# Will this change to a Trainium2 kernel pass its check?

The kernel runs 3 model parts in a row (ditl, mixerb, mamba370) on the 8 cores of one Trainium2 chip. It is written with Tile and Bass and kept as a source tree under src/, which a build step joins into one file. The check builds it, runs it in the instruction-level simulator with the race detector on, and compares the outputs with a reference. The source before the change passes.

## The change

~~~diff
--- a/src/ditl/attention.py
+++ b/src/ditl/attention.py
@@ -11,6 +11,7 @@
     sb, pe, act, dve = prog.sb, prog.pe, prog.act, prog.dve
     with prog.section("attention") as sec:
         a = Attention(prog, sec)
+        warm = lambda n: idle.keep_warm(prog, sec, S_BANKS[0], n)
         a.scores(0, 1, 2)
         v = [qkv.values(prog, sec, 0)]
         a.scores(3)
@@ -23,37 +24,34 @@
         a.exponentials(1)
         v.append(qkv.values(prog, sec, 3))
         a.ready = qkv.copy_values(prog, 1, v[3])
-        a.exped[2] = mod.rest(prog, sec, a.exped[2])
+        a.scores(4)
         a.values(0)
         a.values(1)
         a.scale("b")
+        a.exped[2] = mod.rest(prog, sec, a.exped[2])
+        a.turn("b")
+        a.scores(5)
         a.lent = own.turn(prog, sec, a.filled[1])
-        a.turn("b")
-        a.scores(4, 5, 6, 7)
+        a.scores(6, 7)
         a.rows(2)
+        warm(1)
+        a.rows(3, dve)
         a.exponentials(2)
-        a.rows(3, dve)
-        idle.keep_warm(prog, sec, S_BANKS[0], 1)
         a.exponentials(3)
+        warm(1)
+        a.values(2)
+        a.values(3)
+        a.scale("a")
+        a.turn("a")
         queries = [a.queries(g) for g in range(4)]
         sec.hold(pe, *queries, *prog.both("kz"), sb("val"), sb("ident"), sb("neg_max"), *prog.both("probT"), sb("mixed"))
         sec.hold(act, *queries, *prog.both("probT"), *prog.banks.pairs)
         sec.hold(dve, sb("stat2"), sb("neg_max"), sb("val"), sb("mixed"), sb("qz_a1"), *prog.banks.pairs)
-def attend_rest(prog):
-    sb = prog.sb
-    with prog.section("attention_a") as sec:
-        a = Attention(prog, sec)
-        a.values(2)
-        a.values(3)
-        a.scale("a")
-        a.turn("a")
-        sec.hold(prog.pe, sb("val"), sb("ident"), *prog.both("probT"), sb("mixed"))
-        sec.hold(prog.dve, sb("stat2"), sb("mixed"), prog.banks.pair(O_BANKS[0] // 2))
 class Attention:
     def __init__(self, prog, sec):
         self.prog, self.sec = prog, sec
         self.max, self.filled, self.exped, self.valued = {}, {}, {}, {}
-        self.ready, self.tiles = None, 0
+        self.tiles = 0
     def queries(self, group):
         return self.prog.sb(f"qz_{'ba'[group // 2]}{group % 2}")
     def scores(self, *units):
@@ -92,7 +90,7 @@
     def values(self, group):
         prog, nc, sb, pe, head = self.prog, self.prog.nc, self.prog.sb, self.prog.pe, group % 2
         prob = sb(f"probT_{head}")
-        pe.after(self.exped.get(2 * group + 1), self.ready)
+        pe.after(self.exped[2 * group + 1], self.ready, self.sent if group == 2 else None)
         for i in range(2):
             out = prog.banks.f32(O_BANKS[i])[:, head * 66 : head * 66 + 65]
             for kt in range(4):
@@ -113,5 +111,6 @@
         for i in range(2):
             inst = nc.tensor.transpose(out[:, i, :], sb("mixed")[:, i, :], sb("ident")[:])
         dve.after(pe.up(inst))
-        self.sec.free(dve.up(nc.vector.tensor_copy(dest[:].rearrange("p (b r) t -> p b (r t)", b=2), out)), dest)
+        self.sent = dve.up(nc.vector.tensor_copy(dest[:].rearrange("p (b r) t -> p b (r t)", b=2), out))
+        self.sec.free(self.sent, dest)
 
--- a/src/ditl/loads.py
+++ b/src/ditl/loads.py
@@ -23,7 +23,7 @@
     down = ins["ditl_w_down"]
     mats = [matrix(sb(n), m, run=1024) for n, m in (("w_o", ins["ditl_w_o"][:, :]), ("w_up", ins["ditl_w_up"][:, :]),
                                                     ("w_dn_0", down[0:256, :]), ("w_dn_1", down[256:512, :]))]
-    return [(mod, parts)] + mats
+    return [(mod, parts)] + mats[:2], mats[2:]
 def sliced(prog):
     sb, ins, pid = prog.sb, prog.ins, prog.rank["pool"]
     own = [(sb("xo")[32 * i : 32 * i + 32, :], ins["ditl_x"][bass.ds(pid * 32 + 256 * i, 32), :]) for i in range(2)]
--- a/src/ditl/plan.py
+++ b/src/ditl/plan.py
@@ -11,15 +11,14 @@
 def attend(prog):
     attention.attend(prog)
     prog.exchange.gather("mod_b", prog.sb("mod_mine_b"))
-    prog.exchange.scatter("mix_b", prog.sb("mixT_b"))
+    for half in "ba":
+        prog.exchange.scatter("mix_" + half, prog.sb("mixT_" + half))
     mod.add_rest(prog)
     own.biases(prog)
 def project(prog):
     exchange, sb = prog.exchange, prog.sb
     proj.first(prog)
     exchange.gather("h2_b", sb("h2_b"))
-    attention.attend_rest(prog)
-    exchange.scatter("mix_a", sb("mixT_a"))
     proj.second(prog)
     for name in ("root_b", "h2_a", "root_a"):
         exchange.gather(name, sb(name))
--- a/src/ditl/proj.py
+++ b/src/ditl/proj.py
@@ -20,9 +20,9 @@
 def second(prog):
     sb, pe, dve = prog.sb, prog.pe, prog.dve
     with prog.section("proj_a") as sec:
+        done = attend_out(prog, sec, "a")
         rooted = deviation(prog, sec, sb("root_b"), range(FT), EPS, SQUARE_BANK)
         fold.scale(prog, sec)
-        done = attend_out(prog, sec, "a")
         rounded = residual(prog, sec, "a", done)
         fold.bias(prog, sec)
         centered = center(prog, sec, sb("h2_a"), sb("x1h_a"), SUM_BANK, rounded)
--- a/src/schedule.py
+++ b/src/schedule.py
@@ -62,7 +62,7 @@
         exchange.settle("sp", ["w_in", "w_om", "cd1", "cu1", "td1", "vec_b"])
         mamba.finish(prog)
 def load_ditl(prog):
-    prog.stream.run("loads_ditl", ditl_loads.rest(prog), after=prog.sb("mod_all_a"))
+    prog.stream.run("loads_ditl", ditl_loads.rest(prog)[0], after=prog.sb("mod_all_a"))
 def load_own(prog):
     vec = prog.sb("vec_b")
     prog.read_rank("pool")
@@ -71,7 +71,7 @@
 def load_down(prog):
     vec = prog.sb("vec_b")
     vectors = vector_rows(vec, mixerb_loads.vectors(prog.ins)) + mamba_loads.vectors(prog, vec)
-    loads = [(vec, vectors)] + mixerb_loads.rows(prog) + mixerb_loads.block(prog, 0, run=1024)[0:3]
+    loads = ditl_loads.rest(prog)[1] + [(vec, vectors)] + mixerb_loads.rows(prog) + mixerb_loads.block(prog, 0, run=1024)[0:3]
     prog.stream.run("loads_down", loads, after=prog.sb("h2_all_b"))
 def load_later(prog):
     loads = mixerb_loads.block(prog, 0)[3:] + mamba_loads.heads(prog) + mixerb_loads.block(prog, 1)[0:3]
~~~

## Review

The diff moves attend_rest of src/ditl/attention.py into attend and puts two keep_warm runs on S_BANKS[0] in place of one. What do the full lines of the file show of the waits on banks, on probT, on mixed, and of the value self.sent for group 2?

~~~text
$ cat -n src/ditl/attention.py | sed -n '1,80p'
1	from concourse import mybir
2	from src.common import idle
3	from src.ditl import mod, own, qkv
4	from src.ditl.config import HALF, ROW_AT
5	ALU, ACTF, BF16 = mybir.AluOpType, mybir.ActivationFunctionType, mybir.dt.bfloat16
6	X = mybir.AxisListType.X
7	UNITS = [(qt, head) for half in (1, 0) for head in (0, 1) for qt in (2 * half, 2 * half + 1)]
8	S_BANKS, ST_BANKS, O_BANKS = (0, 1, 2), (3, 4, 5), (6, 7)
9	TURN_AT = 512
10	def attend(prog):
11	    sb, pe, act, dve = prog.sb, prog.pe, prog.act, prog.dve
12	    with prog.section("attention") as sec:
13	        a = Attention(prog, sec)
14	        a.scores(0, 1, 2)
15	        v = [qkv.values(prog, sec, 0)]
16	        a.scores(3)
17	        a.rows(0)
18	        v.append(qkv.values(prog, sec, 1))
19	        a.exponentials(0)
20	        a.rows(1)
21	        v.append(qkv.values(prog, sec, 2))
22	        qkv.copy_values(prog, 0, v[1])
23	        a.exponentials(1)
24	        v.append(qkv.values(prog, sec, 3))
25	        a.ready = qkv.copy_values(prog, 1, v[3])
26	        a.exped[2] = mod.rest(prog, sec, a.exped[2])
27	        a.values(0)
28	        a.values(1)
29	        a.scale("b")
30	        a.lent = own.turn(prog, sec, a.filled[1])
31	        a.turn("b")
32	        a.scores(4, 5, 6, 7)
33	        a.rows(2)
34	        a.exponentials(2)
35	        a.rows(3, dve)
36	        idle.keep_warm(prog, sec, S_BANKS[0], 1)
37	        a.exponentials(3)
38	        queries = [a.queries(g) for g in range(4)]
39	        sec.hold(pe, *queries, *prog.both("kz"), sb("val"), sb("ident"), sb("neg_max"), *prog.both("probT"), sb("mixed"))
40	        sec.hold(act, *queries, *prog.both("probT"), *prog.banks.pairs)
41	        sec.hold(dve, sb("stat2"), sb("neg_max"), sb("val"), sb("mixed"), sb("qz_a1"), *prog.banks.pairs)
42	def attend_rest(prog):
43	    sb = prog.sb
44	    with prog.section("attention_a") as sec:
45	        a = Attention(prog, sec)
46	        a.values(2)
47	        a.values(3)
48	        a.scale("a")
49	        a.turn("a")
50	        sec.hold(prog.pe, sb("val"), sb("ident"), *prog.both("probT"), sb("mixed"))
51	        sec.hold(prog.dve, sb("stat2"), sb("mixed"), prog.banks.pair(O_BANKS[0] // 2))
52	class Attention:
53	    def __init__(self, prog, sec):
54	        self.prog, self.sec = prog, sec
55	        self.max, self.filled, self.exped, self.valued = {}, {}, {}, {}
56	        self.ready, self.tiles = None, 0
57	    def queries(self, group):
58	        return self.prog.sb(f"qz_{'ba'[group // 2]}{group % 2}")
59	    def scores(self, *units):
60	        prog, nc, sb, pe, dve = self.prog, self.prog.nc, self.prog.sb, self.prog.pe, self.prog.dve
61	        for u in units:
62	            (qt, head), out = UNITS[u], prog.banks.f32(S_BANKS[u % 3])
63	            pe.after(self.max.get(u - 3), self.filled.get((u - 3) // 2), self.lent if u == 6 else None)
64	            m = pe.up(nc.tensor.matmul(out, self.queries(u // 2)[:, qt % 2 * 128 : (qt % 2 + 1) * 128], sb(f"kz_{head}")[:], start=True, stop=True))
65	            dve.after(m)
66	            self.max[u] = dve.up(nc.vector.tensor_reduce(sb("neg_max")[:, u : u + 1], out, X, ALU.max, negate=True))
67	    def rows(self, group, lane=None):
68	        prog, nc, sb, pe, lane = self.prog, self.prog.nc, self.prog.sb, self.prog.pe, lane or self.prog.act
69	        at, bank = ROW_AT[group % 2], prog.banks.f32(S_BANKS[(2 * group + 1) % 3])
70	        pe.after(self.max[2 * group + 1])
71	        for i in range(2):
72	            u = 2 * group + i
73	            inst = nc.tensor.matmul(bank[at : at + 1, i * 128 : (i + 1) * 128], sb("neg_max")[:, u : u + 1], sb("ident")[:], start=True, stop=True)
74	        lane.after(pe.up(inst))
75	        dst, src = self.queries(group)[at : at + 1, :], bank[at : at + 1, 0:HALF]
76	        self.filled[group] = lane.up(nc.scalar.copy(dst, src) if lane is prog.act else nc.vector.tensor_copy(dst, src))
77	    def exponentials(self, group):
78	        prog, nc, sb, pe, act, head = self.prog, self.prog.nc, self.prog.sb, self.prog.pe, self.prog.act, group % 2
79	        prob = sb(f"probT_{head}")
80	        pe.after(self.filled[group])
~~~

Lines 57-76 show that scores writes bank u % 3 after max[u-3] and filled[(u-3)//2], with lent only at u == 6, and that rows copies out of the score bank. The rest of self.sent was not in them. What do the later methods wait on for probT, the output banks and mixed?

~~~text
$ cat -n src/ditl/attention.py | sed -n '77,120p'
77	    def exponentials(self, group):
78	        prog, nc, sb, pe, act, head = self.prog, self.prog.nc, self.prog.sb, self.prog.pe, self.prog.act, group % 2
79	        prob = sb(f"probT_{head}")
80	        pe.after(self.filled[group])
81	        for pair in range(2):
82	            n = self.tiles
83	            self.tiles += 1
84	            out = prog.banks.f32(ST_BANKS[n % 3])
85	            pe.after(self.exped.get(n - 3))
86	            for i in range(2):
87	                kt = 2 * pair + i
88	                inst = nc.tensor.matmul(out[:, i * HALF : (i + 1) * HALF], sb(f"kz_{head}")[:, kt * 128 : (kt + 1) * 128], self.queries(group)[:],
89	                                        start=True, stop=True)
90	            act.after(pe.up(inst), self.valued.get(group - 2))
91	            self.exped[n] = act.up(nc.scalar.activation(prob[:, 2 * pair : 2 * pair + 2, :].rearrange("p k q -> p (k q)"), out, ACTF.Exp))
92	    def values(self, group):
93	        prog, nc, sb, pe, head = self.prog, self.prog.nc, self.prog.sb, self.prog.pe, group % 2
94	        prob = sb(f"probT_{head}")
95	        pe.after(self.exped.get(2 * group + 1), self.ready)
96	        for i in range(2):
97	            out = prog.banks.f32(O_BANKS[i])[:, head * 66 : head * 66 + 65]
98	            for kt in range(4):
99	                inst = nc.tensor.matmul(out, prob[:, kt, i * 128 : (i + 1) * 128], sb("val")[:, kt, head, 0:65], start=kt == 0, stop=kt == 3)
100	        self.valued[group] = pe.up(inst)
101	    def scale(self, half):
102	        prog, nc, sb, dve = self.prog, self.prog.nc, self.prog.sb, self.prog.dve
103	        out = prog.banks.wide(O_BANKS[0] // 2, 132).rearrange("p b (h e) -> p b h e", h=2)
104	        inv = sb("stat2")[:].rearrange("p (b h) -> p b h", b=2)
105	        dve.after(self.valued[1 if half == "b" else 3])
106	        dve.after(dve.up(nc.vector.reciprocal(inv, out[:, :, :, 64])))
107	        self.scaled = dve.up(nc.vector.tensor_tensor(sb("mixed")[:].rearrange("p b (h e) -> p b h e", h=2), out[:, :, :, 0:64],
108	                                                     inv.unsqueeze(3).to_broadcast([128, 2, 2, 64]), ALU.mult))
109	    def turn(self, half):
110	        prog, nc, sb, pe, dve = self.prog, self.prog.nc, self.prog.sb, self.prog.pe, self.prog.dve
111	        dest, out = sb("mixT_" + half), prog.banks.pair(O_BANKS[0] // 2)[:].bitcast(BF16).rearrange("p (b c) -> p b c", b=2)[:, :, TURN_AT : TURN_AT + 128]
112	        pe.after(self.scaled)
113	        for i in range(2):
114	            inst = nc.tensor.transpose(out[:, i, :], sb("mixed")[:, i, :], sb("ident")[:])
115	        dve.after(pe.up(inst))
116	        self.sec.free(dve.up(nc.vector.tensor_copy(dest[:].rearrange("p (b r) t -> p b (r t)", b=2), out)), dest)
~~~

Lines 92-116 show probT, output banks and mixed waiting on exped, valued and scaled. Moved warm(1) follows rows(2), which at line 70 waits for max[5], while unit 6 lies in bank 0 until max[6]. Hazards so far: that overwrite, the loan of bank 0, mod.rest's bank, the hold on new users. Where do keep_warm and its bank come from?

~~~text
$ grep -rnE 'keep_warm|S_BANKS|\.lent|attend_rest' src
src/ditl/norm1.py:25:        idle.keep_warm(prog, sec, WARM_BANK, 6)
src/ditl/norm1.py:33:                idle.keep_warm(prog, sec, WARM_BANK, 3)
src/ditl/proj.py:15:        idle.keep_warm(prog, sec, WARM_BANK, 1)
src/ditl/proj.py:31:        idle.keep_warm(prog, sec, WARM_BANK, 2)
src/ditl/proj.py:33:        idle.keep_warm(prog, sec, WARM_BANK, 6)
src/ditl/plan.py:21:    attention.attend_rest(prog)
src/ditl/attention.py:8:S_BANKS, ST_BANKS, O_BANKS = (0, 1, 2), (3, 4, 5), (6, 7)
src/ditl/attention.py:30:        a.lent = own.turn(prog, sec, a.filled[1])
src/ditl/attention.py:36:        idle.keep_warm(prog, sec, S_BANKS[0], 1)
src/ditl/attention.py:42:def attend_rest(prog):
src/ditl/attention.py:62:            (qt, head), out = UNITS[u], prog.banks.f32(S_BANKS[u % 3])
src/ditl/attention.py:63:            pe.after(self.max.get(u - 3), self.filled.get((u - 3) // 2), self.lent if u == 6 else None)
src/ditl/attention.py:69:        at, bank = ROW_AT[group % 2], prog.banks.f32(S_BANKS[(2 * group + 1) % 3])
src/ditl/qkv.py:31:        idle.keep_warm(prog, sec, WARM_BANK, 2)
src/mixerb/sums.py:20:            idle.keep_warm(prog, sec, WARM_BANK, 2)
src/mixerb/sums.py:23:            idle.keep_warm(prog, sec, WARM_BANK, 2)
src/common/idle.py:4:def keep_warm(prog, sec, bank, n):
src/mamba370/plan.py:12:        idle.keep_warm(prog, sec, GATE_BANK, 7)
src/mamba370/out.py:27:        idle.keep_warm(prog, sec, ROW_BANKS[1], 2)
~~~

Line 36 runs idle.keep_warm, imported at line 2 from src/common. What does that function write, at which columns, and does it wait for a reader of the bank?

~~~text
$ cat -n src/common/idle.py | sed -n '1,40p'
1	SETS = {"silu": "silu_and_others", "exp": "natural_log_exp_and_others", "gelu": "gelu_apprx_tanh_and_others"}
2	def table(prog, name):
3	    prog.nc.scalar.preload_act_table_set(SETS[name])
4	def keep_warm(prog, sec, bank, n):
5	    for _ in range(n):
6	        inst = prog.nc.tensor.matmul(prog.banks.f32(bank), prog.sb("zeros")[:, 0:128], prog.sb("zeros")[:], start=True, stop=True)
7	    sec.free(prog.pe.up(inst), prog.sb("zeros"), prog.banks.pair(bank // 2))
~~~

keep_warm is at src/common/idle.py:4-7: it writes the bank with a PE matmul and calls no after itself. Whether PE reaches it only after max[6] depends on the wait helpers. Where are after, up, free and hold, called in attention.py, defined?

~~~text
$ grep -rnE 'def (after|up|free|hold|section|f32|pair|pairs|wide|run|scatter|gather|settle)\b|^class ' src
src/ditl/attention.py:52:class Attention:
src/ditl/ffn.py:11:def up(prog, half):
src/mixerb/channel_mix.py:6:def run(prog, sec, block, mixed):
src/mixerb/channel_mix.py:11:    def up(m):
src/schedule.py:14:def run(tc, ins, outs):
src/common/arena.py:16:class Arena:
src/common/banks.py:4:class Banks:
src/common/banks.py:7:    def pair(self, i):
src/common/banks.py:9:    def f32(self, bank):
src/common/banks.py:13:    def wide(self, i, cols):
src/common/stream.py:2:class Queue:
src/common/stream.py:8:class Stream:
src/common/stream.py:13:    def run(self, name, loads, queue="sp", after=None):
src/common/lanes.py:2:class Lane:
src/common/lanes.py:6:    def up(self, inst):
src/common/lanes.py:10:    def after(self, *marks):
src/common/lanes.py:14:class Section:
src/common/lanes.py:23:    def free(self, mark, *tensors):
src/common/lanes.py:25:    def hold(self, lane, *tensors):
src/common/exchange.py:12:class Exchange:
src/common/exchange.py:25:    def gather(self, name, mine):
src/common/exchange.py:28:    def scatter(self, name, mine):
src/common/exchange.py:37:    def settle(self, queue, loaded):
src/common/program.py:9:class Program:
src/common/program.py:20:    def section(self, name):
src/mamba370/plan.py:7:def run(prog):
src/build.py:43:class Module:
~~~

The grep places Lane and Section in src/common/lanes.py:2-25. keep_warm has no explicit wait, so does up or after add one, and does free or hold order a write within the section?

~~~text
$ cat -n src/common/lanes.py | sed -n '1,50p'
1	ENGINES = ("pe", "act", "dve", "pool")
2	class Lane:
3	    def __init__(self, tc, name, engine):
4	        self.name, self.eng, self.n = name, engine, 0
5	        self.sem = tc.alloc_semaphore("lane_" + name)
6	    def up(self, inst):
7	        inst.then_inc(self.sem, 1)
8	        self.n += 1
9	        return (self, self.n)
10	    def after(self, *marks):
11	        for m in marks:
12	            if m is not None:
13	                self.eng.wait_ge(m[0].sem, m[1])
14	class Section:
15	    def __init__(self, prog, name):
16	        self.prog, self.name, self.done, self.held = prog, name, {}, []
17	    def __enter__(self):
18	        for lane in self.prog.lanes:
19	            lane.n = 0
20	        self.guard = self.prog.tc.tile_critical(name=self.name, done=self.done)
21	        self.guard.__enter__()
22	        return self
23	    def free(self, mark, *tensors):
24	        self.done.setdefault((mark[0].sem, mark[1]), []).extend(t[:] for t in tensors)
25	    def hold(self, lane, *tensors):
26	        self.held.append((lane, tensors))
27	    def loaded(self, sem, count, *tensors):
28	        self.done.setdefault((sem, count), []).extend(t[:] for t in tensors)
29	    def __exit__(self, kind, value, trace):
30	        if kind is None:
31	            for lane, tensors in [h for h in self.held if h[0].n]:
32	                self.free((lane, lane.n), *tensors)
33	            for lane in self.prog.lanes:
34	                if lane.n:
35	                    self.done.setdefault((lane.sem, lane.n), [])
36	        return self.guard.__exit__(kind, value, trace)
37	def make_lanes(tc):
38	    nc = tc.nc
39	    return [Lane(tc, n, e) for n, e in zip(ENGINES, (nc.tensor, nc.scalar, nc.vector, nc.gpsimd))]
~~~

From the same grep: Banks is in src/common/banks.py:4-13. Does f32(bank) give the whole of one bank, in the same memory for unit 6 and keep_warm?

~~~text
$ cat -n src/common/banks.py | sed -n '1,30p'
1	from concourse import mybir
2	F32, BF16 = mybir.dt.float32, mybir.dt.bfloat16
3	WORDS = 512
4	class Banks:
5	    def __init__(self, nc):
6	        self.pairs = [nc.alloc_psum_tensor(f"pair{i}", [128, 2 * WORDS], F32) for i in range(4)]
7	    def pair(self, i):
8	        return self.pairs[i]
9	    def f32(self, bank):
10	        return self.pairs[bank // 2][:, bank % 2 * WORDS : (bank % 2 + 1) * WORDS]
11	    def b16(self, bank):
12	        return self.f32(bank).bitcast(BF16)
13	    def wide(self, i, cols):
14	        return self.pairs[i][:].rearrange("p (b c) -> p b c", b=2)[:, :, :cols]
~~~

attend calls own.turn(prog, sec, a.filled[1]) and mod.rest, both reordered. Which bank and engines does own.turn use, and does its returned mark cover the read of unit 6?

~~~text
$ cat -n src/ditl/own.py | sed -n '1,50p'
1	from concourse import mybir
2	from src.ditl.mod import view
3	from src.ditl.config import B_DN, FT, GATE2, SHIFT2
4	ALU = mybir.AluOpType
5	BANK = 0
6	def turn(prog, sec, free):
7	    nc, sb, pe, act = prog.nc, prog.sb, prog.pe, prog.act
8	    xo, xoT, bank = sb("xo"), sb("xoT"), prog.banks.b16(BANK)
9	    pe.after(free)
10	    for ft in range(FT):
11	        inst = nc.tensor.transpose(bank[:, ft * 64 : (ft + 1) * 64], xo[:, ft * 128 : (ft + 1) * 128], sb("ident")[0:64, 0:64])
12	    m = pe.up(inst)
13	    sec.free(m, xo)
14	    act.after(m)
15	    copied = act.up(nc.scalar.copy(xoT[:].rearrange("p f t -> p (f t)"), bank[:, 0:512]))
16	    sec.free(copied, xoT)
17	    return copied
18	def biases(prog):
19	    nc, sb, pool = prog.nc, prog.sb, prog.pool
20	    mod, col, gated = view(prog), sb("col_a"), sb("gated")
21	    with prog.section("own_biases") as sec:
22	        nc.gpsimd.tensor_copy(sb("shift2")[:], mod[:, SHIFT2, :])
23	        m = pool.up(nc.gpsimd.tensor_tensor(gated[:], mod[:, GATE2, :], col[:, B_DN : B_DN + 8], ALU.mult))
24	        sec.free(m, sb("mod"), col, gated, sb("shift2"))
~~~

mod.rest takes a.exped[2] and now stands after scale("b"), with its bank still unknown. Which banks and waits does src/ditl/mod.py name?

~~~text
$ grep -rnE 'def |BANK|banks|after\(|\.up\(|section|hold|free' src/ditl/mod.py
4:BANK, COND_BANK = 6, 4
5:REST_BANK = 5
7:def project(prog, sec):
9:    w, cond, mine, ps = sb("w_mod_a"), sb("cond"), sb("mod_mine_a"), prog.banks.f32(BANK)
11:    row, col = sb("cond_in"), prog.banks.f32(COND_BANK)[:, 0:1]
12:    m = pe.up(nc.tensor.matmul(col, row[:], sb("ones_row")[0:1, 0:1], start=True, stop=True))
13:    sec.free(m, row, sb("ones_row"))
14:    act.after(m)
15:    m = act.up(nc.scalar.activation(cond[:], col, mybir.ActivationFunctionType.Silu))
16:    sec.free(m, prog.banks.pair(COND_BANK // 2))
17:    pe.after(m)
20:    m = pe.up(inst)
21:    sec.free(m, w, cond)
22:    act.after(m)
23:    m = act.up(nc.scalar.copy(mine[:], ps[:, 0 : mine.shape[1]]))
24:    sec.free(m, mine, prog.banks.pair(BANK // 2))
26:def rest(prog, sec, free):
28:    prog.pe.after(free)
29:    w, cond, mine, ps = sb("w_mod_b"), sb("cond"), sb("mod_mine_b"), prog.banks.f32(REST_BANK)
32:    m = prog.pe.up(inst)
33:    sec.free(m, w, cond)
34:    prog.act.after(m)
35:    m = prog.act.up(nc.scalar.copy(mine[:], ps[:, 0 : mine.shape[1]]))
36:    sec.free(m, mine)
38:def add_up(prog, sec, part):
42:    dve.after(dve.up(nc.vector.tensor_reduce(out, every[:].rearrange("p r g -> p g r"), X, ALU.add)))
43:    m = dve.up(nc.vector.tensor_tensor(out, out, sb("col_m")[:, first : first + every.shape[2]], ALU.add))
44:    sec.free(m, every, sb("col_m"), sb("mod"))
46:def first(prog):
47:    with prog.section("mod_a") as sec:
49:def add_rest(prog):
50:    with prog.section("mod_sum") as sec:
52:def add_ones(prog):
54:    with prog.section("mod_ones") as sec:
56:            m = pool.up(nc.gpsimd.tensor_scalar(col[:, 8 * c : 8 * c + 8], col[:, 8 * c : 8 * c + 8], 1.0, None, ALU.add))
57:        sec.free(m, col)
58:def view(prog):
~~~

Lane.after emits just the waits it is given, up adds one increment, and Section.free fills release marks, so keep_warm waits for nothing in bank 0. REST_BANK is 5, guarded by the free mark; own.turn uses bank 0 and returns an act mark. What order do the split loads and load_down have in the schedule?

~~~text
$ cat -n src/schedule.py | sed -n '14,82p'
14	def run(tc, ins, outs):
15	    prog = Program(tc, ins, outs)
16	    with tc.manual_schedule(), prog.exchange.open() as handle:
17	        prog.exchange.attach(handle)
18	        sb, exchange = prog.sb, prog.exchange
19	        prog.stream.run("loads_vectors", ditl_loads.vectors(prog), "act")
20	        prog.stream.run("loads_first", ditl_loads.first(prog))
21	        consts.first(prog)
22	        qkv.frame(prog)
23	        ditl.modulate(prog)
24	        load_own(prog)
25	        load_ditl(prog)
26	        ditl.begin(prog)
27	        ditl.attend(prog)
28	        ditl.project(prog)
29	        consts.later(prog)
30	        load_down(prog)
31	        ditl.feed_forward(prog)
32	        exchange.let_pass("y0_all_b")
33	        exchange.gather("y0_rest", sb("y0_b")[:, 6:8, :])
34	        load_later(prog)
35	        gains.spread(prog, 0)
36	        fold.scale(prog, 0)
37	        fold.add_up(prog, 0)
38	        mixer.mix(prog, 0, sb("y0_all_b"))
39	        mamba_setup.diagonals(prog)
40	        ffn.down(prog, "a", 0)
41	        gains.spread(prog, 1)
42	        mixer.add(prog, 0, "x2", sb("y0_b")[:, 0:6, :], sb("x2_own"))
43	        load_last(prog)
44	        fold.scale(prog, 1)
45	        ffn.down(prog, "a", 1)
46	        fold.add_up(prog, 1)
47	        exchange.let_pass("x2_all")
48	        exchange.scatter_parts("part_a")
49	        mixer.mix(prog, 1, sb("x2_all"))
50	        idle.table(prog, "exp")
51	        mamba_setup.fold_gain(prog)
52	        finish.finish(prog, "a")
53	        mixer.add(prog, 1, "y1", sb("x2_own")[:], sb("y1"))
54	        mamba.share_stats(prog)
55	        exchange.let_pass("y1_all")
56	        exchange.gather("y0_a", sb("y0_a"))
57	        mamba_setup.join(prog)
58	        finish.store(prog, "b")
59	        mamba.run(prog)
60	        mixer_sums.store(prog)
61	        finish.store(prog, "a")
62	        exchange.settle("sp", ["w_in", "w_om", "cd1", "cu1", "td1", "vec_b"])
63	        mamba.finish(prog)
64	def load_ditl(prog):
65	    prog.stream.run("loads_ditl", ditl_loads.rest(prog), after=prog.sb("mod_all_a"))
66	def load_own(prog):
67	    vec = prog.sb("vec_b")
68	    prog.read_rank("pool")
69	    loads = ditl_loads.sliced(prog) + [(vec, mamba_loads.own_taps(prog, vec))] + mixerb_loads.own(prog)
70	    prog.stream.run("loads_own", loads, "pool")
71	def load_down(prog):
72	    vec = prog.sb("vec_b")
73	    vectors = vector_rows(vec, mixerb_loads.vectors(prog.ins)) + mamba_loads.vectors(prog, vec)
74	    loads = [(vec, vectors)] + mixerb_loads.rows(prog) + mixerb_loads.block(prog, 0, run=1024)[0:3]
75	    prog.stream.run("loads_down", loads, after=prog.sb("h2_all_b"))
76	def load_later(prog):
77	    loads = mixerb_loads.block(prog, 0)[3:] + mamba_loads.heads(prog) + mixerb_loads.block(prog, 1)[0:3]
78	    prog.stream.run("loads_later", loads, after=prog.sb("y0_all_b"))
79	def load_last(prog):
80	    prog.read_rank("sp")
81	    loads = mixerb_loads.block(prog, 1)[3:] + mamba_loads.all_of(prog) + mamba_loads.own_values(prog)
82	    prog.stream.run("loads_last", loads, after=prog.sb("x2_all"))
~~~

The diff moves w_dn_0 and w_dn_1 out of loads_ditl. Who places, loads and reads them, and does mixT_a share memory with another tile?

~~~text
$ grep -rnE 'w_dn|w_up"|mixT_|"mixed"|h2_all_b|load_down|qz_a1' src
src/ditl/plan.py:14:    prog.exchange.scatter("mix_b", prog.sb("mixT_b"))
src/ditl/plan.py:22:    exchange.scatter("mix_a", sb("mixT_a"))
src/ditl/fold.py:9:    w, scaled = sb("w_up"), sb("w_up2")
src/ditl/fold.py:20:    w, out, shift = sb("w_up"), prog.banks.f32(BANK)[:, 0:4], sb("shift2")
src/ditl/attention.py:39:        sec.hold(pe, *queries, *prog.both("kz"), sb("val"), sb("ident"), sb("neg_max"), *prog.both("probT"), sb("mixed"))
src/ditl/attention.py:41:        sec.hold(dve, sb("stat2"), sb("neg_max"), sb("val"), sb("mixed"), sb("qz_a1"), *prog.banks.pairs)
src/ditl/attention.py:50:        sec.hold(prog.pe, sb("val"), sb("ident"), *prog.both("probT"), sb("mixed"))
src/ditl/attention.py:51:        sec.hold(prog.dve, sb("stat2"), sb("mixed"), prog.banks.pair(O_BANKS[0] // 2))
src/ditl/attention.py:107:        self.scaled = dve.up(nc.vector.tensor_tensor(sb("mixed")[:].rearrange("p b (h e) -> p b h e", h=2), out[:, :, :, 0:64],
src/ditl/attention.py:111:        dest, out = sb("mixT_" + half), prog.banks.pair(O_BANKS[0] // 2)[:].bitcast(BF16).rearrange("p (b c) -> p b c", b=2)[:, :, TURN_AT : TURN_AT + 128]
src/ditl/attention.py:114:            inst = nc.tensor.transpose(out[:, i, :], sb("mixed")[:, i, :], sb("ident")[:])
src/ditl/ffn.py:29:    w = prog.both("w_dn")
src/ditl/loads.py:24:    mats = [matrix(sb(n), m, run=1024) for n, m in (("w_o", ins["ditl_w_o"][:, :]), ("w_up", ins["ditl_w_up"][:, :]),
src/ditl/loads.py:25:                                                    ("w_dn_0", down[0:256, :]), ("w_dn_1", down[256:512, :]))]
src/ditl/loads.py:33:    out = {"ditl_" + n: (None, cores) for n in ("cond", "w_q", "w_k", "w_v", "w_up")}
src/schedule.py:30:        load_down(prog)
src/schedule.py:71:def load_down(prog):
src/schedule.py:75:    prog.stream.run("loads_down", loads, after=prog.sb("h2_all_b"))
src/common/memory_map.py:63:_put("w_up", [128, 8, 512], BF16, "boot", "ffn")
src/common/memory_map.py:65:    _put("w_dn_" + _n, [128, 2, 1024], BF16, "boot", "sum0")
src/common/memory_map.py:87:_put("mixed", [128, 2, 128], BF16, "attn", "attn")
src/common/memory_map.py:92:    _put("mixT_" + _h, [128, 8, 32], BF16, "attn", "proj")
src/common/exchange.py:4:    "h2_b": "h2_all_b", "root_b": "root_all_b", "h2_a": "h2_all_a", "root_a": "root_all_a",
~~~

w_dn_0 and w_dn_1 are placed from boot to sum0 (memory_map.py:65), and load_down at schedule.py:30 precedes feed_forward at line 31. mixT_ tiles last attn to proj by line 92; their bytes were not shown. What do neighbouring placements give for the earlier mix_a scatter?

~~~text
$ cat -n src/common/memory_map.py | sed -n '60,118p'
60	_put("w_k", [128, 8, 128], BF16, "boot", "qkv")
61	_put("w_v", [128, 8, 128], BF16, "boot", "qkv")
62	_put("w_o", [128, 8, 1024], BF16, "boot", "proj")
63	_put("w_up", [128, 8, 512], BF16, "boot", "ffn")
64	for _n in "01":
65	    _put("w_dn_" + _n, [128, 2, 1024], BF16, "boot", "sum0")
66	for _i in range(2):
67	    _put(f"g_t{_i}", [128, 768], BF16, "boot", "sum1")
68	    _put(f"b_t{_i}", [128, 768], BF16, "boot", "sum1")
69	    _put(f"tu{_i}", [128, 2, 384], BF16, "boot", "sum1")
70	    _put(f"td{_i}", [128, 3, 256], BF16, "boot", "sum1")
71	    _put(f"cu{_i}", [128, 6, 384], BF16, "boot", "sum1")
72	    _put(f"cd{_i}", [128, 3, 768], BF16, "boot", "sum1")
73	_put("w_in", [128, 8, 772], BF16, "boot", "min")
74	_put("w_om", [128, 2, 1024], BF16, "boot", "mout")
75	for _i in range(4):
76	    _x = _put(f"x{_i}", [128, 1024], BF16, "boot", "norm1", at=110_208 if _i == 0 else None)
77	_put("xh", [128, 4, 1024], BF16, "norm1", "norm1")
78	_put("hT", [128, 8, 512], BF16, "norm1", "qkv")
79	WORK = BUFFERS["hT"][0] + 8192
80	for _n in ("b0", "b1", "a0", "a1"):
81	    _put("qz_" + _n, [128, 256], BF16, "boot", "attn")
82	for _n in "01":
83	    _put("kz_" + _n, [128, 512], BF16, "boot", "attn")
84	_put("val", [128, 4, 2, 66], BF16, "boot", "attn")
85	for _i in range(2):
86	    _put(f"probT_{_i}", [128, 4, 256], BF16, "attn", "attn")
87	_put("mixed", [128, 2, 128], BF16, "attn", "attn")
88	_at["next"] = WORK + 11_776
89	_put("xo", [64, 1024], BF16, "boot", "norm1")
90	_put("xoT", [128, 8, 64], F32, "norm1", "proj")
91	for _h in "ba":
92	    _put("mixT_" + _h, [128, 8, 32], BF16, "attn", "proj")
93	    _put("x1_" + _h, [128, 8, 32], F32, "proj", "sum1")
94	    _put("x1h_" + _h, [128, 8, 32], BF16, "proj", "proj")
95	    _put("h2_" + _h, [128, 8, 32], BF16, "proj", "ffn")
96	    _put("y0_" + _h, [128, 8, 32], BF16, "fin", "min")
97	_put("diag", [128, 18, 128], BF16, "boot", "mixing")
98	_put("ub", [128, 4, 260], BF16, "boot", "min")
99	for _h in "ba":
100	    _put("hid_" + _h, [128, 4, 256], BF16, "ffn", "sum0", at=_x - 8192 if _h == "b" else None)
101	    for _n in "01":
102	        _put(f"part_{_h}_{_n}", [128, 8, 4, 32], BF16, "ffn", "tok1")
103	_put("rows_t", [1, 4, 768], BF16, "proj", "sum0", at=WORK)
104	_put("w_up2", [128, 8, 512], BF16, "proj", "ffn", at=BUFFERS["hT"][0])
105	_put("pre", [128, 4, 256], F32, "ffn", "ffn", at=BUFFERS["w_q"][0])
106	_put("y0_rows_b", [128, 2, 1024], BF16, "fin", "tok1", at=BUFFERS["hT"][0])
107	_put("y0_rows_a", [128, 2, 1024], BF16, "fin", "end")
108	_put("ht", [128, 2, 768], BF16, "tok0", "tok1", at=BUFFERS["w_mod_a"][0])
109	_put("u", [128, 3, 768], BF16, "tok0", "sum1")
110	_put("tu_root", [128, 2, 384], BF16, "tok0", "tok1")
111	_put("x1b", [128, 6, 2, 132], BF16, "chan0", "chan1")
112	_put("hidm", [128, 3, 256], BF16, "chan0", "chan1")
113	_put("pre_m", [128, 3, 256], F32, "chan0", "chan1")
114	_put("mean_diag", [128, 2, 128], BF16, "chan0", "chan1")
115	_put("junk", [128, 2, 128], BF16, "chan0", "chan1")
116	_put("wsum", [128, 384], BF16, "fin", "chan1")
117	_put("stat4", [128, 6], F32, "chan0", "chan1")
118	_put("root16", [128, 2], BF16, "chan0", "chan1")
~~~

memory_map.py:91-92 puts the two mixT_ tiles in separate slots, both attn to proj; line 65 keeps w_dn apart to sum0. The exchange's queues and receive tiles were not read, so the order of mix_a behind mod_b stays open. Does the check confirm the unguarded overwrite of bank 0 by the first warm(1)?

## Verdict

1. The change moves one keep_warm from after rows(3, dve) to between rows(2) and rows(3), and adds one after exponentials(3).
2. Unit 6 lies in bank 0 (attention.py:62, 6 % 3); DVE reduces it at line 66 and raises max[6]. keep_warm (idle.py:6-7) overwrites the whole bank on PE without a wait; lanes.py:10-13 adds only given waits.
3. Before, rows(3, dve) made PE wait for max[7] (line 70), which follows max[6] on DVE. Now PE has waited for max[3], filled[1] and lent for unit 6, max[4] for unit 7, and max[5] in rows(2). None covers max[6]: the PE matmul can meet the DVE read. This fires as a data race.
4. own.turn writes bank 0 after filled[1] (own.py:9); scores(6) waits for its ACT mark at line 63. scores(4) and scores(5) use banks 1 and 2. Closed.
5. mod.rest uses bank 5 after exped[2] and returns a new mark that tile 5 awaits (attention.py:85). Closed.
6. Output banks and mixed: values(2) waits for sent, the DVE copy after both transposes; scale("a") follows valued[3]. Closed.
7. w_dn keeps its own place to sum0 (memory_map.py:65), loaded at schedule.py:30 before feed_forward. The exchange order of mix_a was not read; it stays open but weighs less than step 3.

Forecast: data race.

## The check

~~~text
tile_stack_ditl_mixerb_mamba370.py: 49 modules, 1919 lines
E   concourse.bass_interp.WorkerRaceCondition: Worker process crashed during simulation: 1 (exit code 1), 2 (exit code 1), 3 (exit code 1), 4 (exit code 1), 5 (exit code 1), 6 (exit code 1), 7 (exit code 1), 8 (exit code 1)
E   Worker 1 raised bass_rust.PsumBankConflict: PSUM bank conflict (core 0): DVE READ(pair0) and the earlier PE WRITE(pair0) both use PSUM bank 0, partitions 0-31, and nothing orders them: the earlier instruction is PE instruction #195 and engine DVE is only synchronized with PE instructions through #191. Two engines may not access one 2048-byte PSUM bank within the same 32-partition quadrant at the same time, reads included and whether or not their bytes overlap (here partitions 0-127 on PE and 0-127 on DVE): the bank is one single-ported RAM per partition and the hardware does not arbitrate. On trn2 the NEFF runs to completion and NRT reports TRAINIUM_NC_ERROR_TYPE_PSUM_COLLISION (NRT_EXEC_COMPLETED_WITH_ERR, code 1004), a colliding read can return corrupted data and a colliding Activation or DVE write is mostly dropped; measured for every pairing of a PE write, an Activation read or write and a DVE read or write in one block, clean across quadrants and across banks. Order the two with a semaphore wait, or put them on different banks. (neuron-cc's scheduler fences such pairs, in a 
E   Prior Instruction I-771 :  PE Matmult out=[dt.float32@pair0_set:[[1024, 128], [1, 512]]] in=[dt.bfloat16@timed_kernel/zeros_95_set:[[512, 128], [1, 512]], dt.bfloat16@timed_kernel/zeros_95_set:[[512, 128], [1, 128]]] start_tensor_calc=True stop_tensor_calc=True tile_size=(128, 128) tile_position=(0, 0)  update:S[lane_pe]++1 layer=timed_kernel
E   Current Instruction I-761 : DVE TensorReduce wait:S[lane_pe]>=31 out=[dt.bfloat16@timed_kernel/neg_max_129_set+6:[[8, 128], [1, 1]]] in=[dt.float32@pair0_set:[[1024, 128], [1, 512]]] op=AluOpType.max axis=AxisListType.X negate=True  update:S[lane_dve]++1 layer=timed_kernel
E   Prior WRITE AP: PhysicalAccessPattern(ap=[[1024, 128], [1, 512]], offset=0, dtype=dt.float32, dynamic_ap_info=None, memref='pair0', memsetref='pair0_set', shape_register=None, bass_ap=None)
E   Current READ AP: PhysicalAccessPattern(ap=[[1024, 128], [1, 512]], offset=0, dtype=dt.float32, dynamic_ap_info=None, memref='pair0', memsetref='pair0_set', shape_register=None, bass_ap=None)
E   Prior Instruction Traceback:
E     File "test_sim_stack_ditl_mixerb_mamba370.py", line 1161, in test_tile_stack_ditl_mixerb_mamba370
E       _rtest()
E     File "test_sim_stack_ditl_mixerb_mamba370.py", line 867, in test_tile_stack_ditl_mixerb_mamba370
E       _ret = tile_stack_ditl_mixerb_mamba370_kernel(tc, ins, outs)
E     File "src/main.py:8, in tile_stack_ditl_mixerb_mamba370_kernel
E       schedule__run(tc, ins, outs)
E     File "src/schedule.py:27, in schedule__run
E       ditl_plan__attend(prog)
E     File "src/ditl/plan.py:12, in ditl_plan__attend
E       ditl_attention__attend(prog)
E     File "src/ditl/attention.py:37, in ditl_attention__attend
E       warm(1)
E     File "src/ditl/attention.py:14, in <lambda>
E       warm = lambda n: common_idle__keep_warm(prog, sec, ditl_attention__S_BANKS[0], n)
E     File "src/common/idle.py:6, in common_idle__keep_warm
E       inst = prog.nc.tensor.matmul(prog.banks.f32(bank), prog.sb("zeros")[:, 0:128], prog.sb("zeros")[:], start=True, stop=True)
E   Current Instruction Traceback:
E     File "test_sim_stack_ditl_mixerb_mamba370.py", line 1161, in test_tile_stack_ditl_mixerb_mamba370
E       _rtest()
E     File "test_sim_stack_ditl_mixerb_mamba370.py", line 867, in test_tile_stack_ditl_mixerb_mamba370
E       _ret = tile_stack_ditl_mixerb_mamba370_kernel(tc, ins, outs)
E     File "src/main.py:8, in tile_stack_ditl_mixerb_mamba370_kernel
E       schedule__run(tc, ins, outs)
E     File "src/schedule.py:27, in schedule__run
E       ditl_plan__attend(prog)
E     File "src/ditl/plan.py:12, in ditl_plan__attend
E       ditl_attention__attend(prog)
E     File "src/ditl/attention.py:35, in ditl_attention__attend
E       a.scores(6, 7)
E     File "src/ditl/attention.py:64, in scores
E       self.max[u] = dve.up(nc.vector.tensor_reduce(sb("neg_max")[:, u : u + 1], out, ditl_attention__X, ditl_attention__ALU.max, negate=True))
E   (The other workers' errors are in this exception's `raised`, and on stderr.)
1 failed
~~~

## Finding the cause

The check confirmed a conflict on bank 0: the PE matmul of warm(1) at attention.py:37 against the DVE reduce of scores(6, 7), with nothing ordering the two. Does running rows(3, dve), whose first wait is on max[7], ahead of that warm(1) clear it and leave the rest of the change standing?

The message names a PE matmul writing pair0, bank 0, from warm(1) at attention.py:37, and a DVE TensorReduce reading the same bank, issued by scores(6, 7) at line 35. scores puts unit 6 into S_BANKS[0], as 6 % 3 is 0, and its reduce raises max[6]. keep_warm waits for nothing and writes that whole bank. Ahead of it on PE, scores(7) waits for max[4] and rows(2) for max[5], and both can be met before the reduce of unit 6 has read the bank. Before the change rows(3, dve) stood ahead of keep_warm; its wait for max[7], which DVE raises after max[6], made the bank free. The change's move of the warm-up in front of rows(3, dve) removed that order.

~~~diff
--- a/src/ditl/attention.py
+++ b/src/ditl/attention.py
@@ -34,8 +34,8 @@
         a.lent = own.turn(prog, sec, a.filled[1])
         a.scores(6, 7)
         a.rows(2)
+        a.rows(3, dve)
         warm(1)
-        a.rows(3, dve)
         a.exponentials(2)
         a.exponentials(3)
         warm(1)
~~~

The conflict on bank 0 goes, since PE then passes max[7] before the warm-up matmul. The kernel likely passes; the remaining doubt is the earlier mix_a scatter, because the exchange code was not read.

~~~text
tile_stack_ditl_mixerb_mamba370.py: 49 modules, 1919 lines
Relative error of output 0 in the simulator: 2.399e-03
Relative error of output 1 in the simulator: 4.913e-03
Relative error of output 2 in the simulator: 6.450e-03
1 passed
~~~

The fix was run again with one part left out at a time (lines of the changed kernel):
- src/ditl/attention.py:37: needed; without it: E   KeyError: 3
- src/ditl/attention.py:38: needed; without it: E   concourse.bass_interp.WorkerRaceCondition: Worker process crashed during simulation: 1 (exit code 1), 2 (exit code 1), 3 (exit code 1), 4 (exit code 1), 5 (exit code 1), 6 (exit code 1), 7 (exit c

## Why

In src/ditl/attention.py the change puts warm(1) between rows(2) and rows(3, dve). keep_warm (src/common/idle.py:4-7) writes all of bank 0, half of pair0, with a PE matmul and adds no wait. Unit 6 of scores lies in that bank until the DVE reduce marked max[6] has read it; unit 7 waits for max[4] and rows(2) for max[5], so no PE wait ahead of warm(1) covers max[6]. The check reported PsumBankConflict between this matmul and that reduce. With only those two lines swapped the kernel passed: rows(3, dve) makes PE wait for max[7], which DVE raises after max[6].

In these runs a warm-up matmul on bank 0 collided with the reduce of unit 6 when it stood between rows(2) and rows(3, dve), and held behind the latter's wait for max[7].

Read before the verdict: src/ditl/attention.py:1-80, src/ditl/attention.py:77-120, src/common/idle.py:1-40, src/common/lanes.py:1-50, src/common/banks.py:1-30, src/ditl/own.py:1-50, src/schedule.py:14-82, src/common/memory_map.py:60-118.
